# Will this change to a Trainium2 kernel pass its check?

The kernel runs 3 model parts in a row (llama1b, internvit, internlm) on the 8 cores of one Trainium2 chip. It is written with Tile and Bass and kept as a source tree under src/, which a build step joins into one file. The check builds it, runs it in the instruction-level simulator with the race detector on, and compares the outputs with a reference. The source before the change passes.

## The change

~~~diff
--- a/src/common/rank0.py
+++ b/src/common/rank0.py
@@ -26,12 +26,24 @@
     for dst, src in pairs:
         e.nc.sync.dma_start(out=dst(0), in_=src).then_inc(own.sem, 16)
         e.at[name, "own"] = own.raise_by(16)
-def store(e, pid, i, y, spans, **how):
+LEFT, RIGHT = slice(0, 1024), slice(1024, 2048)
+PARTS = (
+    ("y0a", 0, [(slice(16, 112), LEFT)], [("y0", half, q) for half in range(2) for q in range(2)]),
+    ("y0b", 0, [(slice(0, 112), RIGHT), (slice(0, 16), LEFT)], ["y0_all"]),
+    ("y1a", 1, [(slice(16, 48), LEFT)], [("y1", 0), ("y1", 1)]),
+    ("y1b", 1, [(slice(64, 112), LEFT)], [("y1", 2)]),
+    ("y2", 2, [(slice(16, 32), slice(0, 2048))], [("y2", side, q) for side in range(2) for q in range(2)]),
+)
+def part(e, i):
+    name, y, blocks, marks = PARTS[i]
+    send(e, name, e.y[y], getattr(e.arena, f"y{y}"), blocks, [e.at[m] for m in marks])
+def store(e, pid, i, spans, **how):
+    y = e.y[i]
     for lo, hi in spans:
         dst = e.outs[i][128 * (lo - i) : 128 * (hi - i), :].rearrange("(t c r) n -> c t r n", c=8, r=16)
         r = first_row(lo)
         src = y[:, r : r + 16 * (hi - lo), :].rearrange("c (t r) n -> c t r n", r=16)
         e.nc.sync.dma_start(out=dst, in_=src, cond=pid < 1, **how)
-def store_last(e, pid, y):
-    e.nc.sync.dma_start(out=e.outs[2][:, :].rearrange("(c i) n -> c i n", i=16), in_=y[0:6], cond=pid < 1)
+def store_last(e, pid):
+    e.nc.sync.dma_start(out=e.outs[2][:, :].rearrange("(c i) n -> c i n", i=16), in_=e.y[2][0:6], cond=pid < 1)
 
--- a/src/internvit/attention.py
+++ b/src/internvit/attention.py
@@ -16,8 +16,6 @@
 def output(e, u):
     wo = e.stream.tensor("w2_qkvo")[:, 3072:4096].unsqueeze(1)
     mix.output(e, C, u, wo, e.arena.part2[:, u, :], [e.at["fold", 0]])
-    if u == C.tiles - 1:
-        e.stream.release("w2_qkvo", e.at["2part", u, "pe"])
 def send(e, lo, hi):
     a = e.arena
     after = [e.at["2part", hi - 1, q] for q in range(2)] + [e.at["h21", "got"]]
--- a/src/orders.py
+++ b/src/orders.py
@@ -2,10 +2,9 @@
     F0 Q0 F1 R0 F2 Q1 H0 F3 S0 R1 Q2 D0 H1 R2 Q3 M0 H2 F4 R3 S1 T0 D1 Q4 H3 M1 S2 T1 D2 V0 R4 M2 V1 X0 S3 D3 T2 X1 W0 V2 W1 X2 M3 W2
     H4 F5 S4 Q5 D4 R5 A0 T3 H5 M4 E0 S5 D5 T4 B0 V3 M5 V4 X3 T5 X4 W3 V5 W4 X5 W5"""
 HIDDEN = "G0 G1 G2 A1 E1 G3 B1 G4 G5 G6 G7 I0 I1 I2 I3 I4 I5 I6 I7"
-HAND_OVER = "L1 L2 L3 L4 a0 n0 L5 R0 p0 R1 a1 n1 R2 p1 R3"
-LAYER2_START = "Q0 Q1 v0"
+HAND_OVER = "L1 L2 L3 L4 L5 a0 n0 R0 p0 R1 a1 n1 R2 p1"
 LAYER2 = """
-    S0 S1 D0 M0 D1 S2 T0 D2 M1 S3 T1 M2 D3 S4 D4 V0 M3 T2 V1 M4 T3 X0 X1 V2 W0 W1 X2 T4 V3 W2 V4 X3 X4 W3 W4 N0 R4 P0 N1 R5 P1
-    U0 R6 G0 U1 Z0 Y2 Y3 Y0 y0 G1 z0 G2 Y1 G3 G4"""
-LAYER3 = "K0 Z1 | K1 Z2 | J0 J1 O0 O1"
+    Q0 R3 R4 Q1 v0 S0 D0 S1 M0 S2 D1 T0 M1 D2 S3 T1 D3 S4 M2 D4 V0 M3 T2 V1 T3 X0 V2 M4 W0 X1 V3 T4 X2 W1 X3 V4 W2 X4 W3 W4 R5 N0 R6 P0 N1 P1
+    U0 Y2 G0 b0 Y3 Y0 Y1 Z0 y0 U1 z0 b1 G1 G2 G3 G4"""
+LAYER3 = "K0 K1 Z1 b2 J0 J1 Z2 O0 b3 O1 b4"
 
--- a/src/schedule.py
+++ b/src/schedule.py
@@ -7,7 +7,6 @@
 from src.internlm import plan as lm_plan
 from src.internvit import plan as iv_plan
 from src.llama import plan, rotary
-LEFT, RIGHT = slice(0, 1024), slice(1024, 2048)
 FIRST_LOADS = 13
 def start(e):
     loads = [*plan.loads(e.ins), *iv_plan.loads(e.ins), *lm_plan.loads(e.ins)]
@@ -21,28 +20,19 @@
     return loads[FIRST_LOADS:]
 def run(tc, ins, outs):
     e = Env(tc, ins, outs)
-    nc, a = tc.nc, e.arena
+    nc = tc.nc
     pid = nc.sync.partition_id()
     shapes = ("y0_all", [8, 112, 2048]), ("y1_all", [8, 112, 1024]), ("y2_all", [8, 16, 2048])
-    y0, y1, y2 = (nc.dram_tensor(name, shape, BF) for name, shape in shapes)
+    e.y = [nc.dram_tensor(name, shape, BF) for name, shape in shapes]
     with tc.manual_schedule(engines={mybir.EngineType.SP}):
         with section(e, "layer1"):
             steps.run_early(e, orders.ATTENTION1 + " " + orders.HIDDEN, pid, start(e))
             steps.run_late(e, orders.HAND_OVER)
         with section(e, "layer2"):
-            steps.run_late(e, orders.LAYER2_START)
-            rank0.send(e, "y0a", y0, a.y0, [(slice(16, 112), LEFT)], [e.at["y0", half, q] for half in range(2) for q in range(2)])
             steps.run_late(e, orders.LAYER2)
-            rank0.send(e, "y0b", y0, a.y0, [(slice(0, 112), RIGHT), (slice(0, 16), LEFT)], [e.at["y0_all"]])
-        rank0.store(e, pid, 0, y0, [(t, t + 1) for t in range(6)], max_dma_last_dim=8192)
+        rank0.store(e, pid, 0, [(t, t + 1) for t in range(6)], max_dma_last_dim=8192)
         with section(e, "layer3"):
-            first, second, last = orders.LAYER3.split("|")
-            steps.run_late(e, first)
-            rank0.send(e, "y1a", y1, a.y1, [(slice(16, 48), LEFT)], [e.at["y1", 0], e.at["y1", 1]])
-            steps.run_late(e, second)
-            rank0.send(e, "y1b", y1, a.y1, [(slice(64, 112), LEFT)], [e.at["y1", 2]])
-            steps.run_late(e, last)
-            rank0.send(e, "y2", y2, a.y2, [(slice(16, 32), slice(0, 2048))], [e.at["y2", side, q] for side in range(2) for q in range(2)])
-        rank0.store(e, pid, 1, y1, [(1, 3), (3, 6)])
-        rank0.store_last(e, pid, y2)
+            steps.run_late(e, orders.LAYER3)
+        rank0.store(e, pid, 1, [(1, 3), (3, 6)])
+        rank0.store_last(e, pid)
 
--- a/src/steps.py
+++ b/src/steps.py
@@ -1,4 +1,4 @@
-from src.common import vectors
+from src.common import rank0, vectors
 from src.internlm import down as lm_down
 from src.internlm import front as lm_front
 from src.internlm import tail as lm_tail
@@ -22,7 +22,7 @@
     "Q": iv_project.run, "v": iv_project.value_rows, "S": iv_attention.scores, "D": iv_attention.maxima, "M": iv_attention.max_rows,
     "T": iv_attention.weights, "V": iv_attention.values, "X": iv_attention.columns, "W": iv_attention.output,
     "N": iv_middle.norm, "P": iv_middle.spread, "U": iv_up.run, "G": iv_down.run, "Z": iv_tail.run,
-    "y": lm_front.norm, "z": lm_front.spread, "K": lm_up.run, "J": lm_down.run, "O": lm_tail.run,
+    "b": rank0.part, "y": lm_front.norm, "z": lm_front.spread, "K": lm_up.run, "J": lm_down.run, "O": lm_tail.run,
 }
 EXP, GELU, SILU = "natural_log_exp_and_others", "gelu_apprx_tanh_and_others", "silu_and_others"
 def after_early(e, step, pid, held):
@@ -66,9 +66,11 @@
         iv_front.ones(e)
     elif step == "P0":
         e.exchange.credit("part2 free", [e.arena.h3Tb[:]], [e.at[o, "sent"] for o in ("o20", "o21", "o23")])
-    elif step == "R6":
+    elif step == "P1":
+        e.stream.release("w2_qkvo", e.at["2part", 4, "pe"], e.at["h31", "got"])
         for j in range(0, 8, 2):
             e.stream.release(("w_down", j), e.at["down"], e.at["h31", "got"])
+    elif step == "R6":
         e.exchange.credit("hid free", [e.arena.h4T[:], e.arena.recv4[:]], [e.at["down"]])
         lm_down.clear(e)
 def run_early(e, order, pid, held):
~~~

## Review

No result has been printed yet. The change reorders layer 2 steps, moves the release of w2_qkvo to step P1, and turns the sends of y into steps. Which files does src/ hold?

~~~text
$ wc -l src/*
    1 src/NAME
  206 src/build.py
   12 src/common/arena.py
   15 src/common/banks.py
   17 src/common/config.py
   26 src/common/consts.py
   22 src/common/env.py
   21 src/common/exchange.py
    9 src/common/gated.py
   24 src/common/lanes.py
   10 src/common/loads.py
   13 src/common/matmul.py
   33 src/common/mix.py
    8 src/common/names.py
   27 src/common/norm.py
   79 src/common/places.py
   36 src/common/rank0.py
    7 src/common/rows.py
   22 src/common/sections.py
   11 src/common/shards.py
   71 src/common/softmax.py
   32 src/common/stream.py
   24 src/common/turn.py
   34 src/common/vectors.py
    2 src/internlm/config.py
   18 src/internlm/down.py
   20 src/internlm/front.py
    9 src/internlm/plan.py
   10 src/internlm/tail.py
   19 src/internlm/up.py
   24 src/internvit/attention.py
    5 src/internvit/config.py
   20 src/internvit/down.py
   18 src/internvit/fold.py
   16 src/internvit/front.py
   24 src/internvit/middle.py
    9 src/internvit/plan.py
   42 src/internvit/project.py
   15 src/internvit/spread.py
   14 src/internvit/tail.py
   20 src/internvit/up.py
   25 src/llama/attention.py
    3 src/llama/config.py
   40 src/llama/front.py
   20 src/llama/hidden.py
   49 src/llama/middle.py
   14 src/llama/plan.py
   30 src/llama/rotary.py
   54 src/llama/tail.py
    6 src/main.py
   10 src/orders.py
   47 src/schedule.py
   81 src/steps.py
 1424 total
~~~

The list shows that src/steps.py has 81 lines and src/common/stream.py has 32. Which functions do the step letters Q, R, v, N, P, U, G, Y, Z, K, J and O call in src/steps.py, and which extra actions follow each of them?

~~~text
$ cat -n src/steps.py | sed -n '1,80p'
1	from src.common import vectors
2	from src.internlm import down as lm_down
3	from src.internlm import front as lm_front
4	from src.internlm import tail as lm_tail
5	from src.internlm import up as lm_up
6	from src.internvit import attention as iv_attention
7	from src.internvit import down as iv_down
8	from src.internvit import fold as iv_fold
9	from src.internvit import front as iv_front
10	from src.internvit import middle as iv_middle
11	from src.internvit import project as iv_project
12	from src.internvit import tail as iv_tail
13	from src.internvit import up as iv_up
14	from src.llama import attention, front, hidden, middle, rotary, tail
15	EARLY = {
16	    "F": front.columns, "Q": front.project, "R": rotary.products, "H": rotary.heads, "S": attention.scores, "D": attention.maxima,
17	    "M": attention.max_rows, "T": attention.weights, "V": attention.values, "X": attention.columns, "W": attention.output,
18	    "A": middle.residual, "E": middle.scale, "B": middle.spread, "G": lambda e, j: hidden.run(e, 0, j), "I": lambda e, j: hidden.run(e, 1, j),
19	}
20	LATE = {
21	    "L": tail.left, "a": tail.sum_left, "n": iv_front.norm, "p": iv_front.spread, "R": tail.right, "Y": tail.sum_right,
22	    "Q": iv_project.run, "v": iv_project.value_rows, "S": iv_attention.scores, "D": iv_attention.maxima, "M": iv_attention.max_rows,
23	    "T": iv_attention.weights, "V": iv_attention.values, "X": iv_attention.columns, "W": iv_attention.output,
24	    "N": iv_middle.norm, "P": iv_middle.spread, "U": iv_up.run, "G": iv_down.run, "Z": iv_tail.run,
25	    "y": lm_front.norm, "z": lm_front.spread, "K": lm_up.run, "J": lm_down.run, "O": lm_tail.run,
26	}
27	EXP, GELU, SILU = "natural_log_exp_and_others", "gelu_apprx_tanh_and_others", "silu_and_others"
28	def after_early(e, step, pid, held):
29	    if step in ("F0", "F1", "F2"):
30	        rotary.load(e, 3 + int(step[1]))
31	    if step == "F1":
32	        vectors.load_biases(e)
33	        vectors.load_gains(e, [n for n in vectors.GAINS if n != "llama1b_g_a"], e.nc.sync)
34	    elif step == "W0":
35	        middle.own(e, pid)
36	        vectors.turn_biases(e)
37	    elif step == "B0":
38	        e.sp.wait(e.at["h0", "got"])
39	        e.stream.want(*held)
40	    elif step == "W5":
41	        through = [lane.last() for lane in (e.pe, e.act, e.dve, e.pool)]
42	        e.stream.join(12, *through)
43	        e.stream.join(13, *through)
44	    elif step == "I0":
45	        tail.clear(e)
46	        iv_fold.run(e, 0, [e.at["columns", 1]])
47	    elif step == "I4":
48	        iv_fold.run(e, 1, [e.at["fold", 0]])
49	    elif step == "I7":
50	        e.at["hTB free"] = e.pe.last()
51	        e.nc.scalar.preload_act_table_set(EXP)
52	SENDS = {
53	    "L2": lambda e: tail.send_left(e, 0), "L5": lambda e: tail.send_left(e, 1),
54	    "R1": lambda e: tail.send_right(e, 0, 2), "R3": lambda e: tail.send_right(e, 2, 4),
55	    "R4": lambda e: tail.send_right(e, 4, 5), "R5": lambda e: tail.send_right(e, 5, 6), "R6": lambda e: tail.send_right(e, 6, 7),
56	    "W0": lambda e: iv_attention.send(e, 0, 1), "W2": lambda e: iv_attention.send(e, 1, 3), "W4": lambda e: iv_attention.send(e, 3, 5),
57	    "G0": lambda e: iv_down.send(e, 0, 1), "G2": lambda e: iv_down.send(e, 1, 3), "G4": lambda e: iv_down.send(e, 3, 5),
58	}
59	TABLES = {"N1": GELU, "U1": EXP, "y0": SILU}
60	def after_late(e, step):
61	    if step in SENDS:
62	        SENDS[step](e)
63	    if step in TABLES:
64	        e.nc.scalar.preload_act_table_set(TABLES[step])
65	    if step == "L2":
66	        iv_front.ones(e)
67	    elif step == "P0":
68	        e.exchange.credit("part2 free", [e.arena.h3Tb[:]], [e.at[o, "sent"] for o in ("o20", "o21", "o23")])
69	    elif step == "R6":
70	        for j in range(0, 8, 2):
71	            e.stream.release(("w_down", j), e.at["down"], e.at["h31", "got"])
72	        e.exchange.credit("hid free", [e.arena.h4T[:], e.arena.recv4[:]], [e.at["down"]])
73	        lm_down.clear(e)
74	def run_early(e, order, pid, held):
75	    for step in order.split():
76	        EARLY[step[0]](e, int(step[1]))
77	        after_early(e, step, pid, held)
78	def run_late(e, order):
79	    for step in order.split():
80	        LATE[step[0]](e, int(step[1]))
~~~

src/steps.py maps the letters at lines 15 to 26, and line 71 releases w_down after R6, which the change moves to P1. How do release, want and join in src/common/stream.py order the refills of a weight slot?

~~~text
$ cat -n src/common/stream.py | sed -n '1,32p'
1	class Stream:
2	    def __init__(self, e, tensors, now):
3	        self.e, self.tensors = e, tensors
4	        self.queue, self.free, self.slot_of, self.mark, self.n = [], [(s, ()) for s in range(now)], {}, {}, 0
5	        self.touched = set()
6	    def want(self, *loads):
7	        self.queue += loads
8	        self.feed()
9	    def feed(self):
10	        e = self.e
11	        while self.queue and self.free:
12	            key, parts = self.queue.pop(0)
13	            s, marks = self.free.pop(0)
14	            self.n += 1
15	            e.sp.wait(*marks)
16	            gate = e.gate(f"load{self.n}", [self.tensors[s]])
17	            for i, (out, src) in enumerate(parts(self.tensors[s])):
18	                if i and key == "w_q":
19	                    gate = e.gate(f"load{self.n}b", [self.tensors[s]])
20	                e.nc.sync.dma_start(out=out, in_=src).then_inc(gate.sem, 16)
21	                self.mark[key] = self.mark[key, i] = gate.raise_by(16)
22	            self.slot_of[key] = s
23	            self.touched.add(s)
24	    def tensor(self, key):
25	        self.touched.add(self.slot_of[key])
26	        return self.tensors[self.slot_of[key]]
27	    def release(self, key, *marks):
28	        self.free.append((self.slot_of[key], marks))
29	        self.feed()
30	    def join(self, slot, *marks):
31	        self.free.append((slot, marks))
32	        self.feed()
~~~

The earlier lines of src/steps.py gave the step tables; the placement of memory is not yet shown. At which offsets does src/common/places.py put each tensor and weight slot?

~~~text
$ cat -n src/common/places.py | sed -n '1,79p'
1	from math import prod
2	from src.common.names import BF, F32
3	SLOT, SLOTS = 8192, 12
4	TOP = SLOT * SLOTS
5	LATE = (TOP + 96448, TOP + 104640)
6	PLAN = {
7	    "ident": (TOP, [128, 128], BF),
8	    "mask": (TOP + 256, [128, 128], BF),
9	    "pick": (TOP + 512, [128, 208], BF),
10	    "cols": (TOP + 928, [128, 8], F32),
11	    "gains": (TOP + 960, [128, 80], BF),
12	    "z": (TOP + 1312, [128, 2, 4, 65], BF),
13	    "small": (TOP + 2368, [128, 48], F32),
14	    "eps": (TOP + 2560, [128, 1], F32),
15	    "small2": (TOP + 112832, [128, 64], F32),
16	    "ones": (TOP + 113088, [128, 112], BF),
17	    "x1": (TOP + 2592, [128, 2048], F32),
18	    "own": (TOP + 10784, [128, 2048], BF),
19	    "y0": (TOP + 10784, [128, 2048], BF),
20	    "xn": (TOP + 14880, [128, 2048], BF),
21	    "junk": (TOP + 14880, [128, 2048], BF),
22	    "xn2": (TOP + 14880, [128, 1024], BF),
23	    "brow": (TOP + 16928, [33, 1024], BF),
24	    "hs": (TOP + 18976, [128, 2, 16, 48], BF),
25	    "vecrows": (TOP + 18976, [128, 128], BF),
26	    "hs2a": (TOP + 18976, [128, 8, 32], BF),
27	    "hs2b": (TOP + 19488, [128, 8, 48], BF),
28	    "hs3a": (TOP + 20256, [128, 8, 16], BF),
29	    "hs3b": (TOP + 20512, [128, 8, 64], BF),
30	    "hs4": (TOP + 21536, [128, 16, 16], BF),
31	    "hTA": (TOP + 22048, [128, 8, 768], BF),
32	    "silu": (TOP + 34336, [128, 2, 384], F32),
33	    "pT": (TOP + 37408, [128, 2, 6, 4, 128], BF),
34	    "part": (TOP + 49696, [128, 3, 2048], BF),
35	    "recvA": (TOP + 61984, [128, 3, 2048], BF),
36	    "recvB": (TOP + 74272, [128, 3, 2048], BF),
37	    "xT": (TOP + 86560, [128, 2, 16, 128], BF),
38	    "qT": (TOP + 94752, [128, 4, 768], BF),
39	    "kT": (TOP + 100896, [128, 1, 768], BF),
40	    "v": (TOP + 102432, [128, 6, 1, 65], BF),
41	    "qk": (TOP + 103232, [128, 2, 5, 64], F32),
42	    "rot_a": (TOP + 105792, [128, 5, 64], F32),
43	    "rot_b": (TOP + 107072, [128, 5, 64], F32),
44	    "turned": (TOP + 108352, [128, 2, 5, 64], BF),
45	    "trig": (TOP + 109632, [128, 3, 6, 32], BF),
46	    "mix": (TOP + 110784, [128, 2, 4, 64], BF),
47	    "mixT": (TOP + 111808, [128, 2, 2, 128], BF),
48	    "hTB": (TOP + 37408, [128, 8, 768], BF),
49	    "hid": (TOP + 49696, [128, 8, 768], BF),
50	    "partL": (TOP + 61984, [128, 5, 1024], BF),
51	    "recvL": (TOP + 72224, [128, 5, 1024], BF),
52	    "recvR": (TOP + 22048, [128, 7, 1024], BF),
53	    "flat": (TOP + 91680, [128, 1024], BF),
54	    "h2Ta": (TOP + 36384, [128, 8, 256], BF),
55	    "h2Tb": (TOP + 40480, [128, 8, 384], BF),
56	    "v2": (TOP + 46624, [128, 5, 2, 65], BF),
57	    "v2T": (TOP + 47936, [128, 640], BF),
58	    "mix2": (TOP + 47936, [128, 2, 2, 64], BF),
59	    "mix2T": (TOP + 48448, [128, 2, 1, 128], BF),
60	    "q2T": (TOP + 82464, [128, 2, 640], BF),
61	    "k2T": (TOP + 85024, [128, 2, 640], BF),
62	    "p2T": (TOP + 66080, [128, 2, 5, 2, 128], BF),
63	    "part2": (TOP + 36384, [128, 5, 1024], BF),
64	    "recv2": (TOP + 72224, [128, 5, 1024], BF),
65	    "x1b": (TOP + 87584, [128, 1024], F32),
66	    "h3Ta": (TOP + 93728, [128, 8, 128], BF),
67	    "h3Tb": (TOP + 36384, [128, 8, 512], BF),
68	    "hid2": (TOP + 82464, [128, 4, 640], BF),
69	    "recvM": (TOP + 46624, [128, 1, 1024], BF),
70	    "partM": (TOP + 61984, [128, 5, 1024], BF),
71	    "y1": (TOP + 91680, [128, 1024], BF),
72	    "h4T": (TOP + 49696, [128, 8, 256], BF),
73	    "recv4": (TOP + 53792, [128, 2, 1024], BF),
74	    "part4": (TOP + 57888, [128, 2048], BF),
75	    "hid3T": (TOP + 22048, [128, 8, 96], BF),
76	    "silu3": (TOP + 23584, [128, 2, 384], F32),
77	    "y2": (TOP + 2592, [128, 2048], BF),
78	}
79	END = max(at + (4 if dt is F32 else 2) * prod(shape[1:]) for at, shape, dt in PLAN.values())
~~~

Stream refills wait on the marks given to release (src/common/stream.py lines 15 and 27 to 29), and partL, p2T and partM overlap from TOP+66080. Which buffers do the tail steps L, a, R and Y touch, and with which waits?

~~~text
$ cat -n src/llama/tail.py | sed -n '1,54p'
1	from src.common import rows
2	from src.common.loads import view
3	from src.common.matmul import share
4	from src.common.names import OP
5	from src.llama.middle import ROWS
6	PIECE_SLOT = (0, 1, 2, 3, 0, 0, 1)
7	PIECE_SENT = ("l0", "l0", "l1", "l1", "r0", "r4", "r0")
8	PIECE_SEND = ("r0", "r0", "r2", "r2", "r4", "r5", "r6")
9	def down(e, t, q, dst, free=()):
10	    e.pe.wait(e.at["product", 15])
11	    pairs = []
12	    for j in range(8):
13	        key = ("w_down", j - j % 2)
14	        w = view(e.stream.tensor(key), [2, 2048])[:, j % 2, 512 * q : 512 * q + 512]
15	        pairs.append((e.arena.hid[:, j, 128 * t : 128 * t + 128], w, e.stream.mark[key]))
16	    e.at["down"], done = share(e, pairs, dst, (e.act, e.dve)[q % 2], free)
17	    return done
18	def left(e, t):
19	    for q in range(2):
20	        e.at["left", t, q] = down(e, t, q, e.arena.partL[:, t - 1, 512 * q : 512 * q + 512])
21	def send_left(e, half):
22	    a, (lo, hi) = e.arena, ((0, 2), (2, 5))[half]
23	    e.exchange.send(f"l{half}", a.recvL[:, lo:hi, :], a.partL[:, lo:hi, :], [a.recvL, a.partL], [e.at["left", hi, q] for q in range(2)], **rows.BY_ROWS)
24	def clear(e):
25	    e.pool.wait(e.at["columns", 1])
26	    e.pool.settle()
27	    e.at["y0 clear"] = e.pool.mark(e.nc.gpsimd.memset(e.arena.y0[32:64, 0:1024], 0.0))
28	    e.pool.settle()
29	def sum_left(e, half):
30	    nc, a, dve, rw = e.nc, e.arena, e.dve, ROWS[half]
31	    dve.wait(e.at["y0 clear"])
32	    for q in range(2):
33	        cols = slice(512 * q, 512 * q + 512)
34	        b = e.banks.next(e.pe)
35	        dve.wait(rows.gather(e, b, [(t, a.recvL[:, t - 1, cols], e.at[f"l{half}", "got"]) for t in ((1, 2), (3, 4, 5))[half]]))
36	        b.free = e.at["y0", half, q] = dve.mark(nc.vector.tensor_tensor(out=a.y0[rw, cols], in0=b.f[rw, :], in1=a.x1[rw, cols], op=OP.add))
37	def right(e, i):
38	    t, side = max(i - 1, 0), min(i, 1)
39	    for q in range(2):
40	        dst = e.arena.partL[:, PIECE_SLOT[i], 512 * q : 512 * q + 512]
41	        e.at["right", i, q] = down(e, t, 2 * side + q, dst, [e.at[PIECE_SENT[i], "sent"]])
42	def send_right(e, lo, hi):
43	    a, s = e.arena, PIECE_SLOT[lo]
44	    after = [e.at["right", hi - 1, q] for q in range(2)] + [e.at["l1", "got"]]
45	    e.exchange.send(f"r{lo}", a.recvR[:, lo:hi, :], a.partL[:, s : s + hi - lo, :], [a.recvR, a.partL], after, **rows.BY_ROWS)
46	def sum_right(e, q):
47	    nc, a, dve = e.nc, e.arena, e.dve
48	    cols = slice(512 * (q % 2), 512 * (q % 2) + 512)
49	    piece = lambda t, i: (t, a.recvR[:, i, cols], e.at[PIECE_SEND[i], "got"])
50	    b = e.banks.next(e.pe)
51	    dve.wait(rows.gather(e, b, [piece(0, 0)] if q < 2 else [piece(t, t + 1) for t in range(6)]))
52	    n, out = 16 if q < 2 else 112, slice(512 * q, 512 * q + 512)
53	    dve.wait(*e.at["normed2", 0], *e.at["normed2", 1])
54	    b.free = e.at["y0_all"] = dve.mark(nc.vector.tensor_tensor(out=a.y0[0:n, out], in0=b.f[0:n, :], in1=a.x1[0:n, out], op=OP.add))
~~~

The placement table lists the overlaps, but the waits of the middle part are not yet shown. What do steps T and W in the attention file wait for?

~~~text
$ cat -n src/internvit/attention.py | sed -n '1,24p'
1	from src.common import mix, softmax
2	from src.common.rows import BY_ROWS
3	from src.internvit.config import ATTENTION as C
4	def scores(e, u):
5	    softmax.scores(e, C, u, [e.at["qkv2", i, u0] for i in (0, 1) for u0 in (0, 2)])
6	def maxima(e, u):
7	    softmax.maxima(e, C, u, [e.at["1maxT", 5]])
8	def max_rows(e, u):
9	    softmax.max_rows(e, C, u)
10	def weights(e, u):
11	    softmax.weights(e, C, u, [e.at["r2", "sent"]])
12	def values(e, u):
13	    mix.values(e, C, u, [e.at["v2"]], [e.at["v2T"]])
14	def columns(e, u):
15	    mix.columns(e, C, u)
16	def output(e, u):
17	    wo = e.stream.tensor("w2_qkvo")[:, 3072:4096].unsqueeze(1)
18	    mix.output(e, C, u, wo, e.arena.part2[:, u, :], [e.at["fold", 0]])
19	    if u == C.tiles - 1:
20	        e.stream.release("w2_qkvo", e.at["2part", u, "pe"])
21	def send(e, lo, hi):
22	    a = e.arena
23	    after = [e.at["2part", hi - 1, q] for q in range(2)] + [e.at["h21", "got"]]
24	    e.exchange.send(f"o2{lo}", a.recv2[:, lo:hi, :], a.part2[:, lo:hi, :], [a.recv2, a.part2], after, **BY_ROWS)
~~~

The PSUM banks are not yet shown. How does src/common/banks.py hand out banks to the steps?

~~~text
$ cat -n src/common/banks.py | sed -n '1,15p'
1	from src.common.names import BF, F32
2	class Bank:
3	    def __init__(self, ap):
4	        self.f, self.b, self.free = ap, ap.bitcast(BF), None
5	class Banks:
6	    def __init__(self, nc):
7	        self.tensor = nc.alloc_psum_tensor("banks", [128, 8, 512], F32)
8	        self.ring, self.n = [Bank(self.tensor[:, i, :]) for i in range(8)], 0
9	    def next(self, lane):
10	        b = self.ring[self.n % 8]
11	        assert b.free != "held", f"bank {self.n % 8} is taken again before its reader is known"
12	        self.n += 1
13	        lane.wait(b.free)
14	        b.free = "held"
15	        return b
~~~

The change adds part() to src/common/rank0.py and the diff shows just the last lines of its send function. What does rank0.send wait for and what does it read and write?

~~~text
$ cat -n src/common/rank0.py | sed -n '1,36p'
1	from concourse.replica_groups import get_cc_xor_peer_info
2	from src.common.rows import first_row
3	ENGINES = {rank: 16 if rank < 4 else 8 for rank in range(1, 8)}
4	ARRIVALS = sum(ENGINES.values())
5	def send(e, name, out, tensor, blocks, after):
6	    g, first = e.nc.gpsimd, 112 - out.shape[1] if out.shape[1] > 16 else 16
7	    pairs = [(lambda r, rw=rw, cols=cols: out[r, rw.start - first : rw.stop - first, cols], tensor[rw, cols]) for rw, cols in blocks]
8	    got, sent = e.gate("got_" + name, [out]), e.gate("sent_" + name, [tensor])
9	    arrivals = ARRIVALS * len(pairs)
10	    e.pool.wait(*after)
11	    for arm in g.switch_core_id(n=512):
12	        rank = arm.logical % 8
13	        if rank:
14	            to = get_cc_xor_peer_info(arm.logical, rank, node_id_4=arm.node_id_4)
15	            assert bin(to.peer_dma_mask).count("1") == ENGINES[rank]
16	            for dst, src in pairs:
17	                g.remote_dma(dst(rank), src, got.sem, sent.sem, pid=to.peer_pid, routing_id=to.peer_routing_id, dma_engine_mask=to.peer_dma_mask)
18	            g.sem_inc(got.sem, arrivals)
19	            if ENGINES[rank] < 16:
20	                g.sem_inc(sent.sem, (16 - ENGINES[rank]) * len(pairs))
21	        else:
22	            g.sem_inc(sent.sem, 16 * len(pairs))
23	    e.at[name, "got"], e.at[name, "sent"] = got.raise_by(arrivals), sent.raise_by(16 * len(pairs))
24	    own = e.gate("own_" + name, [out, tensor])
25	    e.sp.wait(*after)
26	    for dst, src in pairs:
27	        e.nc.sync.dma_start(out=dst(0), in_=src).then_inc(own.sem, 16)
28	        e.at[name, "own"] = own.raise_by(16)
29	def store(e, pid, i, y, spans, **how):
30	    for lo, hi in spans:
31	        dst = e.outs[i][128 * (lo - i) : 128 * (hi - i), :].rearrange("(t c r) n -> c t r n", c=8, r=16)
32	        r = first_row(lo)
33	        src = y[:, r : r + 16 * (hi - lo), :].rearrange("c (t r) n -> c t r n", r=16)
34	        e.nc.sync.dma_start(out=dst, in_=src, cond=pid < 1, **how)
35	def store_last(e, pid, y):
36	    e.nc.sync.dma_start(out=e.outs[2][:, :].rearrange("(c i) n -> c i n", i=16), in_=y[0:6], cond=pid < 1)
~~~

Hazards named: R3 moves from the end of HAND_OVER to behind Q0, and R4 moves ahead of S0; the w2_qkvo refill now waits for h31; y0a and y0b move on gpsimd and sync; bank rotation changes. The marks named so far do not show which waits protect partM, which overlaps partL and p2T. What does src/internvit/down.py wait for before G0 to G4 write and send?

~~~text
$ cat -n src/internvit/down.py | sed -n '1,20p'
1	from src.common.loads import view
2	from src.common.matmul import share
3	from src.common.rows import BY_ROWS
4	SLOT = (4, 0, 1, 2, 3)
5	def run(e, u):
6	    a = e.arena
7	    w, part = view(e.stream.tensor("w2_down"), [4, 1024]), a.partM[:, SLOT[u], :]
8	    e.pe.wait(e.at["fold", 1], e.at["gelu", min(u, 1)])
9	    free = [e.at["r5", "sent"], e.at["r6", "sent"]] if u else [e.at["2values", 4]]
10	    for q in range(2):
11	        cols = slice(512 * q, 512 * q + 512)
12	        pairs = [(a.hid2[:, j, 128 * u : 128 * u + 128], w[:, j, cols]) for j in range(4)]
13	        m, e.at["down2", u, q] = share(e, pairs, part[:, cols], (e.act, e.dve)[q], free)
14	    if u == 4:
15	        e.stream.release("w2_down", m)
16	def send(e, lo, hi):
17	    a, s = e.arena, SLOT[lo]
18	    recv, at = (a.recv2, lo) if lo else (a.recvM, 0)
19	    after = [e.at["down2", hi - 1, q] for q in range(2)] + [e.at["h31", "got"] if lo else None]
20	    e.exchange.send(f"m{lo}", recv[:, at : at + hi - lo, :], a.partM[:, s : s + hi - lo, :], [recv, a.partM], after, **BY_ROWS)
~~~

The new order swaps softmax steps, so PSUM ring and statistics columns matter. How many banks does each S, D, M and T step hold, and where do the maxima lie?

~~~text
$ cat -n src/common/softmax.py | sed -n '1,71p'
1	from src.common.names import AF, AXIS, OP
2	def groups(c, t):
3	    n = 128 * (t + 1 if c.causal else c.tiles)
4	    main, out = min(n, 512), []
5	    for lo, hi in ((0, main), (main, n)):
6	        if hi > lo:
7	            per = min(512 // (hi - lo), c.heads)
8	            out += [(list(range(h, h + per)), lo, hi) for h in range(0, c.heads, per)]
9	    return out, n
10	def scores(e, c, t, ready):
11	    nc, a, pe = e.nc, e.arena, e.pe
12	    q, k = getattr(a, c.q), getattr(a, c.k)
13	    e.at[c.tag + "scores", t] = []
14	    pe.wait(*ready)
15	    banks, n = groups(c, t)
16	    for hs, lo, hi in banks:
17	        b, w = e.banks.next(pe), hi - lo
18	        masked = c.causal and hi == n
19	        for i, h in enumerate(hs):
20	            o = b.f[:, i * w : (i + 1) * w]
21	            ins = nc.tensor.matmul(out=o, lhsT=q[:, h, 128 * t : 128 * t + 128], rhs=k[:, h % k.shape[1], lo:hi], start=True, stop=not masked)
22	            if masked:
23	                ins = nc.tensor.matmul(out=o[:, w - 128 : w], lhsT=a.ident[:], rhs=a.mask[:], start=False, stop=True)
24	        e.at[c.tag + "scores", t].append((b, pe.mark(ins), hs, lo, w))
25	def maxima(e, c, t, free=()):
26	    nc, a, dve = e.nc, e.arena, e.dve
27	    z, top = a.z[:, t % 2, 0 : c.heads, 64], getattr(a, c.small)[:, c.top + 2 * c.heads * (t % 2) :]
28	    todo = e.at[c.tag + "scores", t]
29	    split = todo[-1][3] > 0
30	    dve.wait(e.at.get((c.tag + "maxT", t - 2)), e.at.get((c.tag + "max", t - 2)), *free)
31	    for b, m, hs, lo, w in todo:
32	        dve.wait(m)
33	        at = (c.heads if lo else 0) + hs[0]
34	        dst = top[:, at : at + len(hs)] if split else z[:, hs[0] : hs[-1] + 1]
35	        b.free = dve.mark(nc.vector.tensor_reduce(out=dst, in_=b.f[:, 0 : len(hs) * w].rearrange("p (h n) -> p h n", n=w), axis=AXIS.X, op=OP.max, negate=True))
36	    if split:
37	        dve.wait(b.free)
38	        dve.mark(nc.vector.tensor_tensor(out=z, in0=top[:, 0 : c.heads], in1=top[:, c.heads : 2 * c.heads], op=OP.min))
39	    e.at[c.tag + "max", t] = dve.last()
40	def max_rows(e, c, t):
41	    nc, a, pe, act = e.nc, e.arena, e.pe, e.act
42	    b = e.banks.next(pe)
43	    pe.wait(e.at[c.tag + "max", t])
44	    for h in range(c.heads):
45	        ins = nc.tensor.transpose(out=b.b[0:65, 128 * h : 128 * h + 128], in_=a.z[:, t % 2, h, :], identity=a.ident[:])
46	    e.at[c.tag + "maxT", t] = pe.mark(ins)
47	    act.wait(e.at[c.tag + "maxT", t], e.at[c.tag + "max", t])
48	    row = getattr(a, c.q)[64:65, :, 128 * t : 128 * t + 128]
49	    b.free = e.at[c.tag + "row", t] = act.mark(nc.scalar.copy(out=row, in_=b.b[64:65, 0 : 128 * c.heads].rearrange("p (h n) -> p h n", h=c.heads)))
50	def weights(e, c, t, free=()):
51	    nc, a, pe, act = e.nc, e.arena, e.pe, e.act
52	    q, k, p = getattr(a, c.q), getattr(a, c.k), getattr(a, c.p)
53	    here, n, per = slice(128 * t, 128 * t + 128), t + 1 if c.causal else c.tiles, 4 // c.heads
54	    pe.wait(e.at[c.tag + "row", t])
55	    act.wait(e.at.get((c.tag + "values", t - 2)), *free)
56	    for r0 in range(0, n, per):
57	        b, rs = e.banks.next(pe), range(r0, min(r0 + per, n))
58	        for i, r in enumerate(rs):
59	            keys = slice(128 * r, 128 * r + 128)
60	            if k.shape[1] == 1:
61	                ins = nc.tensor.matmul(out=b.f[:], lhsT=k[:, 0, keys], rhs=q[:, :, here], start=True, stop=not c.causal or r < t)
62	                if c.causal and r == t:
63	                    ins = nc.tensor.matmul(out=b.f[:], lhsT=a.mask[:], rhs=a.ident[:].unsqueeze(1).broadcast_to([128, 4, 128]), start=False, stop=True)
64	            else:
65	                for h in range(c.heads):
66	                    at = 128 * (c.heads * i + h)
67	                    ins = nc.tensor.matmul(out=b.f[:, at : at + 128], lhsT=k[:, h, keys], rhs=q[:, h, here], start=True, stop=True)
68	        e.at[c.tag + "weights", t] = pe.mark(ins)
69	        act.wait(e.at[c.tag + "weights", t])
70	        src = b.f[:, 0 : 128 * c.heads * len(rs)].rearrange("p (r h n) -> p r h n", h=c.heads, n=128)
71	        b.free = e.at[c.tag + "exp", t] = act.mark(nc.scalar.activation(out=p[:, t % 2, rs.start : rs.stop], in_=src, func=AF.Exp, scale=0.125))
~~~

The waits of T, V, X and W decide whether p2T, mix2 and mix2T are reused too early in the new order. Which marks do values, columns and output in src/common/mix.py wait for, and how many banks do they take?

~~~text
$ cat -n src/common/mix.py | sed -n '1,33p'
1	from src.common.matmul import share
2	from src.common.names import OP
3	from src.common.turn import turn
4	def values(e, c, t, ready=(), free=()):
5	    nc, a, pe, dve = e.nc, e.arena, e.pe, e.dve
6	    p, v, n = getattr(a, c.p), getattr(a, c.v), t + 1 if c.causal else c.tiles
7	    b = e.banks.next(pe)
8	    pe.wait(e.at[c.tag + "exp", t], *ready)
9	    for h in range(c.heads):
10	        for r in range(n):
11	            ins = nc.tensor.matmul(out=b.f[:, 65 * h : 65 * h + 65], lhsT=p[:, t % 2, r, h, :], rhs=v[:, r, h % v.shape[2], :], start=r == 0, stop=r == n - 1)
12	    e.at[c.tag + "values", t] = pe.mark(ins)
13	    o = b.f[:, 0 : 65 * c.heads].rearrange("p (h n) -> p h n", h=c.heads)
14	    at = c.inv + c.heads * (t % 2)
15	    inv = getattr(a, c.small)[:, at : at + c.heads].unsqueeze(2)
16	    dve.wait(e.at[c.tag + "values", t], e.at.get((c.tag + "mix", t - 2)))
17	    dve.wait(dve.mark(nc.vector.reciprocal(out=inv, in_=o[:, :, 64:65])), e.at.get((c.tag + "mixT", t - 2)), *free)
18	    b.free = e.at[c.tag + "mix", t] = dve.mark(nc.vector.tensor_tensor(out=getattr(a, c.mix)[:, t % 2], in0=o[:, :, 0:64], in1=inv.broadcast_to([128, c.heads, 64]), op=OP.mult))
19	def columns(e, c, t):
20	    a, dve, mix, mixT = e.arena, e.dve, getattr(e.arena, c.mix), getattr(e.arena, c.mixT)
21	    b = e.banks.next(e.pe)
22	    e.pe.wait(e.at[c.tag + "mix", t])
23	    n = c.heads // 2
24	    e.at[c.tag + "mixT", t] = turn(e, b, [mix[:, t % 2, 2 * j : 2 * j + 2, :] for j in range(n)])
25	    dve.wait(e.at[c.tag + "mixT", t], e.at.get((c.tag + "part", t - 2, "pe")))
26	    b.free = e.at[c.tag + "mixed", t] = dve.mark(dve.copy(mixT[:, t % 2], b.b[:, 0 : 128 * n].rearrange("p (j n) -> p j n", j=n)))
27	def output(e, c, t, wo, part, ready=(), free=()):
28	    mixT = getattr(e.arena, c.mixT)
29	    e.pe.wait(e.at[c.tag + "mixed", t], *ready)
30	    for q, lane in enumerate(c.out_lanes):
31	        cols = slice(512 * q, 512 * q + 512)
32	        pairs = [(mixT[:, t % 2, j, :], wo[:, j, cols]) for j in range(c.heads // 2)]
33	        e.at[c.tag + "part", t, "pe"], e.at[c.tag + "part", t, q] = share(e, pairs, part[:, cols], e.act if lane == "a" else e.dve, free)
~~~

src/common/softmax.py lines 16 and 17 take one bank per group; mix.py lines 16, 17 and 25 find their marks. The steps L, R, W and G all call share, whose body has not been read. Does share in src/common/matmul.py wait for the weight marks and the free marks, and which mark does e.at down become?

~~~text
$ cat -n src/common/matmul.py | sed -n '1,13p'
1	def chain(e, out, pairs):
2	    last = len(pairs) - 1
3	    for i, (lhsT, rhs, *marks) in enumerate(pairs):
4	        e.pe.wait(*marks)
5	        ins = e.nc.tensor.matmul(out=out, lhsT=lhsT, rhs=rhs, start=i == 0, stop=i == last)
6	    return e.pe.mark(ins)
7	def share(e, pairs, dst, lane, free=()):
8	    rows = dst.shape[0]
9	    b = e.banks.next(e.pe)
10	    done = chain(e, b.f[0:rows, 0 : dst.shape[1]], pairs)
11	    lane.wait(done, *free)
12	    b.free = lane.mark(lane.copy(dst, b.f[0:rows, 0 : dst.shape[1]]))
13	    return done, b.free
~~~

share waits on the PE mark and the free marks (src/common/matmul.py lines 10 to 12). Unread, among others: src/common/norm.py, src/common/turn.py, src/common/rows.py. Does the changed kernel pass the check?

## Verdict

1. The change moves R3 to R6, the softmax steps, U1 and the y sends, and releases w2_qkvo at P1.
2. partL/p2T: R4 waits for r0 sent, R5 for r4, R6 for r0 (tail.py 7, 41); T0 follows R3 and ACT waits for r2 sent (attention.py 11).
3. partM: G1 still follows R5 and R6 and waits for r5 and r6 sent (internvit/down.py 9).
4. Softmax buffers: from tile 2 on, the marks fetched with get have to be set by an earlier step for their waits to be made. M0, M1, M2 precede D2, D3, D4; V0, V1, V2 precede T2, T3, T4; X0, X1, X2 precede V2, V3, V4; W0, W1, W2 precede X2, X3, X4.
5. Banks: five tiles give three banks per S; S1, M0, S2 take 3+1+3=7 before D1 frees, under 8 (softmax.py 2 to 9).
6. Weights: the free order stays w2_qkvo, w_down, w2_up, w2_down; after the release at P1, e.sp waits for 2part 4, already set, and h31 got before a load into the slot of w2_qkvo (stream.py 15).
7. y sends: b0 and b1 wait for marks already set; y0b follows Y1, y1b follows Z2.
8. Deadlock weighs most: the waits checked are for marks set earlier in the same program, in an earlier step or in the same one (softmax.py 46 and 47). norm.py, turn.py and rows.py stay unread, a small open risk. Likely passes.

Forecast: passes.

## The check

~~~text
tile_stack_llama1b_internvit_internlm.py: 51 modules, 1271 lines
Relative error of output 0 in the simulator: 4.035e-03
Relative error of output 1 in the simulator: 5.367e-03
Relative error of output 2 in the simulator: 6.606e-03
1 passed
~~~

## What the pass rests on

The changed kernel passed, with relative errors of 4.035e-03, 5.367e-03 and 6.606e-03. R3 now follows Q0 in layer 2, still ahead of T0, whose exponentials wait for r2 sent at src/internvit/attention.py line 11. Does T0 race with the r2 send once that wait is taken away?

The wait for r2 sent keeps the ACT exponentials of T0 from writing p2T, which starts at TOP+66080, while the r2 send still reads partL slots 2 and 3, which start at TOP+61984+2*2048=TOP+66080. R3, now in layer 2 ahead of T0, issues that send. R4 waits for r0 sent and R5 for r4 sent, so neither stands in for it. Without the wait, the race detector should report the write of p2T against the remote read of partL.

~~~diff
--- a/src/internvit/attention.py
+++ b/src/internvit/attention.py
@@ -8,7 +8,7 @@
 def max_rows(e, u):
     softmax.max_rows(e, C, u)
 def weights(e, u):
-    softmax.weights(e, C, u, [e.at["r2", "sent"]])
+    softmax.weights(e, C, u)
 def values(e, u):
     mix.values(e, C, u, [e.at["v2"]], [e.at["v2T"]])
 def columns(e, u):
~~~

The build should succeed and the simulator should stop in layer 2 with a RaceCondition between the activation that writes p2T in T0 and the r2 remote broadcast that reads partL slots 2 and 3.

~~~text
tile_stack_llama1b_internvit_internlm.py: 51 modules, 1271 lines
E   concourse.bass_interp.WorkerRaceCondition: Worker process crashed during simulation: 1 (exit code 1), 2 (exit code 1), 3 (exit code 1), 4 (exit code 1), 5 (exit code 1), 6 (exit code 1), 7 (exit code 1), 8 (exit code 1)
E   Worker 1 raised bass_rust.RaceCondition: Single-core race (core 0)
E   WRITE(timed_kernel/p2T_163) without proper synchronization with prior op READ(timed_kernel/partL_151) that updates sent_r2 to 16, but this WRITE only waited on sent_r2 >= 0. The prior op reads the source of core 0's remote-DMA group 13: 1 of 8 directions arrived; core 0 semaphore 185: arrival value 2, this WRITE is ordered after 0 (semaphore values counted in increments since the start of the program).
E   Prior Instruction I-2565 :  PL RemoteDMABroadcastHostgenTriggerAnt wait:S[internvit_g_m]>=16 out=[dt.bfloat16@timed_kernel/recvR_153_set+2048:[[7168, 128], [1, 2048]]] in=[dt.bfloat16@timed_kernel/partL_151_set+2048:[[5120, 128], [1, 2048]]] contiguous_bytes=4096 remote_sem=185 remote_sem_name=got_r2 local_sem_update=SyncUpdate(sync_type='semaphore', id=186, ant_name='sent_r2', update_mode='sem-add-imm', update_value=16, update_reg=None) src_stride_d=4194304 src_stride_i=262144 src_stride_j=0 dst_stride_s=4194304 dst_stride_i=262144 dst_stride_j=0 dim_i=16 dim_j=1 dst_shared=False cce=0 cce_dtype=0 replica_group_size=8 port_peer_only=False  layer=timed_kernel
E   Current Instruction I-2678 : ACT Activation wait:S[pe]>=198 out=[dt.bfloat16@timed_kernel/p2T_163_set:[[2560, 128], [1, 512]]] in=[dt.float32@banks_set+2048:[[4096, 128], [1, 512]], 0, 0.125, 0] func=ActivationFunctionType.Exp  update:S[act]++1 layer=timed_kernel
E   Prior READ AP: PhysicalAccessPattern(ap=[[5120, 16], [1, 2048]], offset=2048, dtype=dt.bfloat16, dynamic_ap_info=None, memref='timed_kernel/partL_151', memsetref='timed_kernel/partL_151_set', shape_register=None, bass_ap=None)
E   Current WRITE AP: PhysicalAccessPattern(ap=[[2560, 128], [1, 512]], offset=0, dtype=dt.bfloat16, dynamic_ap_info=None, memref='timed_kernel/p2T_163', memsetref='timed_kernel/p2T_163_set', shape_register=None, bass_ap=None)
E   Shadow view of prior READ:571
E   Shadow view of current WRITE:660
E   Prior Instruction Traceback:
E     File "test_sim_stack_llama1b_internvit_internlm.py", line 1161, in test_tile_stack_llama1b_internvit_internlm
E       _rtest()
E     File "test_sim_stack_llama1b_internvit_internlm.py", line 867, in test_tile_stack_llama1b_internvit_internlm
E       _ret = tile_stack_llama1b_internvit_internlm_kernel(tc, ins, outs)
E     File "src/main.py:6, in tile_stack_llama1b_internvit_internlm_kernel
E       schedule__run(tc, ins, outs)
E     File "src/schedule.py:32, in schedule__run
E       steps__run_late(e, orders__LAYER2)
E     File "src/steps.py:83, in steps__run_late
E       steps__after_late(e, step)
E     File "src/steps.py:62, in steps__after_late
E       steps__SENDS[step](e)
E     File "src/steps.py:54, in <lambda>
E       "R1": lambda e: llama_tail__send_right(e, 0, 2), "R3": lambda e: llama_tail__send_right(e, 2, 4),
E     File "src/llama/tail.py:45, in llama_tail__send_right
E       e.exchange.send(f"r{lo}", a.recvR[:, lo:hi, :], a.partL[:, s : s + hi - lo, :], [a.recvR, a.partL], after, **common_rows__BY_ROWS)
E     File "src/common/exchange.py:12, in send
E       e.nc.gpsimd.remote_dma_broadcast_einops(out, src, remote_sem=got.sem, local_sem=sent.sem, sizes=sizes or None, **kind, **extra)
E     File "concourse/bass.py", line 830, in remote_dma_broadcast_einops
E   Current Instruction Traceback:
E     File "test_sim_stack_llama1b_internvit_internlm.py", line 1161, in test_tile_stack_llama1b_internvit_internlm
E       _rtest()
E     File "test_sim_stack_llama1b_internvit_internlm.py", line 867, in test_tile_stack_llama1b_internvit_internlm
E       _ret = tile_stack_llama1b_internvit_internlm_kernel(tc, ins, outs)
E     File "src/main.py:6, in tile_stack_llama1b_internvit_internlm_kernel
E       schedule__run(tc, ins, outs)
E     File "src/schedule.py:32, in schedule__run
E       steps__run_late(e, orders__LAYER2)
E     File "src/steps.py:82, in steps__run_late
...
E     File "src/common/softmax.py:71, in common_softmax__weights
E       b.free = e.at[c.tag + "exp", t] = act.mark(nc.scalar.activation(out=p[:, t % 2, rs.start : rs.stop], in_=src, func=common_names__AF.Exp, scale=0.125))
E   caused by RuntimeError: in instruction I-2678: OpDebugInfo(OpDebugInfoData { op_name: None, tensorizer_id: None, filename: Some("tile_stack_llama1b_internvit_internlm.py"), lineno: Some(652), bass_funcname: Some("common_softmax__weights"), kernel_name: Some("test_tile_stack_llama1b_internvit_internlm:timed_kernel"), 
E   (The other workers' errors are in this exception's `raised`, and on stderr.)
1 failed
~~~

## Why

In src/common/places.py, p2T starts at TOP+66080, the address of slot 2 of partL (TOP+61984 plus 2 times 2048 bytes). R3 sends slots 2 and 3 of partL as r2; the change moves it from the end of HAND_OVER to behind Q0 in layer 2, still ahead of T0. The wait for r2 sent at line 11 of src/internvit/attention.py, a line the change does not touch, orders T0's exponentials after that read. The changed kernel passed; with that wait removed, the run ended in a RaceCondition between the ACT write of p2T and the r2 read of partL. These runs do not isolate the other moves.

With R3 ahead of T0, the p2T write over partL passed with the wait on sent_r2 and raced without it.

Read before the verdict: src/steps.py:1-80, src/common/stream.py:1-32, src/common/places.py:1-79, src/llama/tail.py:1-54, src/internvit/attention.py:1-24, src/common/banks.py:1-15, src/common/rank0.py:1-36, src/internvit/down.py:1-20, src/common/softmax.py:1-71, src/common/mix.py:1-33, src/common/matmul.py:1-13.
